# Will this change to a Trainium2 kernel pass its check?

The kernel runs 3 model parts in a row (ast, sdxl, stablelm) on the 8 cores of one Trainium2 chip. It is written with Tile and Bass and kept as a source tree under src/, which a build step joins into one file. The check builds it, runs it in the instruction-level simulator with the race detector on, and compares the outputs with a reference. The source before the change passes.

## The change

~~~diff
--- a/src/ast/layer.py
+++ b/src/ast/layer.py
@@ -4,7 +4,7 @@
 from src.common.attend import attend
 from src.common.consts import clear_qk, zero_row
 from src.common.dims import CORES, OWN
-def run(k, p, fillers, sdxl):
+def run(k, p, fillers, constants, sdxl):
     nc = k.nc
     clear_qk(k, p.Q, p.K, p.V)
     loaded = k.loaded("x", nc.vector)
@@ -15,7 +15,7 @@
         x = p.x_in if i == 0 else p.x
         qkv(k, p, i, x, [(x[:, a:z], tally, mark) for a, z, tally, mark in pieces], fillers.pop(0))
         p.ones = zero_row(k, p.Q)
-        attend(k, p, HEADS, window=26)
+        attend(k, p, HEADS, window=30, filler=constants if i == 0 else None)
         if i == 1:
             sdxl.load_wide(k, ("b_o",))
         pieces = out(k, p, i)
--- a/src/ast/plan.py
+++ b/src/ast/plan.py
@@ -7,7 +7,7 @@
 COLUMN_KEYS = ("g_a", "b_a", "b_q", "b_k", "g_m", "b_m", "b_up")
 WIDE_KEYS = ("b_v", "b_o", "b_down")
 def columns(k):
-    parts = [((key, i), k.ins[f"ast_{key}"][i, :]) for i in range(LAYERS) for key in COLUMN_KEYS]
+    parts = [(key, k.ins[f"ast_{key}"].rearrange("l n -> (l n)")) for key in COLUMN_KEYS]
     return Columns(k, "ast", KEPT + KEPT_PLAN["cols"][0], parts, SHARED + SHARED_PLAN["scratch"][0])
 def weights(k):
     out = []
--- a/src/common/arena.py
+++ b/src/common/arena.py
@@ -18,15 +18,15 @@
     recs=(27520, 64),
     onehot=(27584, 1024),
     nmc=(28608, 64),
-    nmcT=(28672, 576),
-    kvc=(29248, 832),
-    lm_tables=(30080, 512),
-    lm_cos=(30592, 672),
-    lm_sin=(31264, 672),
-    lm_masks=(31936, 512),
-    idle=(32448, 1024),
+    nmcT=(28672, 1152),
+    kvc=(29824, 832),
+    lm_tables=(30656, 512),
+    lm_cos=(31168, 672),
+    lm_sin=(31840, 672),
+    lm_masks=(32512, 512),
+    idle=(33024, 1024),
 )
-KEPT_BYTES = 33472
+KEPT_BYTES = 34048
 SHARED = KEPT + KEPT_BYTES
 SHARED_PLAN = dict(
     qT=(0, 1920),
@@ -45,7 +45,8 @@
     Vc=(35840, 3840),
     mem=(62208, 4096),
     memT=(51968, 4096),
-    PTc=(23296, 3840),
+    q2=(18688, 3840),
+    PTc=(22528, 3840),
     mix_tok=(27904, 2560),
     hT_all=(6400, 15360),
     sdxl_part=(21760, 15360),
--- a/src/common/attend.py
+++ b/src/common/attend.py
@@ -1,16 +1,18 @@
 from src.common.dims import ACTF, ALU, AXIS, BF16, HEAD, P, SCALE, UNIT
 from src.common.heads import mix_plan
 V_COLS = HEAD + 2
-def attend(k, p, heads, window):
+def attend(k, p, heads, window, filler=None):
     ex, nc = k.exchange, k.nc
     att = Attention(k, heads, p)
     k.stream.window(window, p.got["v"])
     def after_unit(u):
         k.dve.wait(nc.gpsimd, k.dve.at)
         ex.send("mix", mix_plan(heads, u, p.mixT, p.mix_in))
-    ready_qk = p.got["k"] + [p.got["q"], (k.pool, p.ones), (k.act, k.act.at)]
+    ready_qk = [p.got["k"], p.got["q"], (k.pool, p.ones), (k.act, k.act.at)]
     ex.sent("mix").wait(nc.vector, ex.sent("mix").at)
-    k.warm(14, k.arena.banks[7])
+    if filler:
+        filler()
+    k.warm(10, k.arena.banks[7])
     att.run(ready_qk, [p.got["v"]], after_unit)
     p.got["mix"] = ex.got("mix", 8 * heads.slots)
     nc.scalar.preload_act_table(ACTF.Gelu_apprx_tanh)
@@ -30,11 +32,12 @@
             tally.wait(nc.tensor, mark)
         last = len(self.h.units) - 1
         steps = [(u, tb, half) for u in range(last + 1) for tb in range(3) for half in range(2)]
-        def scores(n):
+        def scores(n, warm=0):
             for s in steps[:n]:
                 self.score(*s)
+                self.k.warm(warm, self.a_bank)
             del steps[:n]
-        scores(8)
+        scores(8, warm=1)
         self.row(0)
         lag = None
         for u in range(last + 1):
--- a/src/common/consts.py
+++ b/src/common/consts.py
@@ -12,9 +12,10 @@
 class Columns:
     def __init__(self, k, name, offset, parts, rows_at):
         self.k, self.name, self.parts, self.first = k, f"{name}_cols", parts, {}
-        total = 0
+        total, self.layer_cols = 0, {}
         for key, src in parts:
             self.first[key] = total
+            self.layer_cols[key] = src.shape[-1] // P // 2
             total += src.shape[-1] // P
         assert total <= P
         self.total = total
@@ -37,7 +38,8 @@
         for eng in (nc.vector, nc.scalar):
             k.dve.wait(eng, m)
     def get(self, key, start=0, n=1):
-        at = self.first[key] + start
+        key, layer = key if isinstance(key, tuple) else (key, 0)
+        at = self.first[key] + layer * self.layer_cols[key] + start
         return self.cols[:, at : at + n]
 def clear_qk(k, Q, K, V):
     nc = k.nc
--- a/src/common/core.py
+++ b/src/common/core.py
@@ -21,6 +21,8 @@
         self.idle_mark = self.dve.at
     def warm(self, n, bank):
         nc = self.nc
+        if not n:
+            return
         self.dve.wait(nc.tensor, self.idle_mark)
         bank.claim(nc.tensor)
         for _ in range(n):
--- a/src/common/qkv.py
+++ b/src/common/qkv.py
@@ -10,10 +10,6 @@
     for name, out, mine in (("k", p.kT, banks[0:2]), ("q", p.qT, banks[2:4])):
         channel_blocks(k, s, name, out, mine)
         plan = k_plan(s.heads, p.kT, p.K) if name == "k" else q_plan(s.heads, p.qT, p.Q)
-        if name == "k":
-            k.exchange.send(name, plan, ends=lambda d: f"k{d}")
-            p.got[name] = [k.exchange.got(f"k{d}", 1) for d in range(8)]
-            continue
         k.exchange.send(name, plan)
         p.got[name] = k.exchange.got(name, 8)
     for n, (entry, col, at, cols) in enumerate(s.pieces):
--- a/src/schedule.py
+++ b/src/schedule.py
@@ -25,7 +25,9 @@
     with section(k, "ast"):
         k.stream.add(stream_order(k, a, s, q))
         a.cols.load()
-        k.stream.window(31)
+        k.stream.window(2)
+        k.loaded("ast_cols", nc.sync)
+        k.stream.window(30)
         s.cols.load()
         q.cols.load()
         q.load_angles(k)
@@ -39,17 +41,18 @@
             memory.values(k, s)
         def warm():
             k.warm(8, k.arena.banks[5])
-        pieces = ast.run(k, a, [warm, warm, lambda: memory.turn(k, s), keys_values], s)
+        def constants():
+            s.cols.turn(k.arena.banks[5])
+            lm_plan.constants(k, q, *k.arena.banks[4:6])
+        pieces = ast.run(k, a, [warm, warm, lambda: memory.turn(k, s), keys_values], constants, s)
         ast.gather(k, a, y0_all)
         memory.send(k, s)
         s.load_wide(k, ("b_co", "b_down"))
     with section(k, "sdxl_attention", apart=(y0_all,)):
-        s.cols.turn(k.arena.banks[5])
         pieces = sdxl.attention(k, s, a.y0, pieces, a.x_mark)
         hand_over(k, y0_all, "y0", ranks=(0,))
     store(tc, outs[0], y0_all)
     with section(k, "sdxl"):
-        lm_plan.constants(k, q, *k.arena.banks[4:6])
         pieces = sdxl.rest(k, s, pieces)
     with section(k, "lm_heads", apart=(y1_all,)):
         lm.heads(k, q, pieces)
--- a/src/sdxl/cross_attention.py
+++ b/src/sdxl/cross_attention.py
@@ -1,93 +1,96 @@
 from src.common.dims import ACTF, ALU, AXIS, BF16, HEAD, OWN, P, SCALE
 from src.common.norm import layer_norm
-from src.common.qkv import Split, channel_blocks
+from src.common.proj import block_T
 from src.common.residual import project
-from src.sdxl.config import CHUNKS, EPS, HEADS, MEM, PIECES, WIDTH
-PARTS = ((0, 4), (4, 4), (8, 2))
-def sides(n):
-    return ((0, slice(0, HEAD), slice(0, n)), (1, slice(HEAD, P), slice(4, 4 + n)))
+from src.sdxl.config import CHUNKS, EPS, MEM, PIECES
+GROUPS = ((0, 4), (4, 4), (8, 2))
+V_COLS = HEAD + 1
 def queries(k, p, pieces):
-    cols = p.cols
+    nc, cols = k.nc, p.cols
     sources = [(p.x[:, a:z], tally, mark) for a, z, tally, mark in pieces]
     g, b = (lambda c: cols.get("g_c", c)), (lambda c: cols.get("b_c", c))
-    for tally, mark in layer_norm(k, p.x, sources, EPS, CHUNKS, g, b, k.arena.banks[6:8], on_act=3, filler=lambda: k.warm(8, k.arena.banks[5])):
-        tally.wait(k.nc.tensor, mark)
-    split = Split("sdxl", HEADS, CHUNKS, blocks=(("0", 5), ("1", 5)), pieces=PIECES)
-    k.exchange.sent("q").wait(k.nc.vector, k.exchange.sent("q").at)
-    channel_blocks(k, split, "cq", p.qT, k.arena.banks[0:2])
+    warm = lambda: k.warm(8, k.arena.banks[5])
+    for tally, mark in layer_norm(k, p.x, sources, EPS, CHUNKS, g, b, k.arena.banks[6:8], on_act=3, filler=warm):
+        tally.wait(nc.tensor, mark)
+    for half, bank in enumerate(k.arena.banks[0:2]):
+        w = k.stream.use(f"sdxl_cq{half}")
+        bank.claim(nc.tensor)
+        for j in range(5):
+            ins = block_T(k, bank.ap[:, j * OWN : (j + 1) * OWN], w, j * P, k.norm.hT, CHUNKS)
+        m = k.pe.tick(ins)
+        k.stream.release(f"sdxl_cq{half}", m)
+        k.pe.wait(nc.vector, m)
+        src = bank.ap[:, : 5 * OWN].rearrange("p (j n) -> p j n", j=5)
+        for side, rows in enumerate((slice(0, HEAD), slice(HEAD, P))):
+            k.dve.tick(nc.vector.tensor_copy(p.q2[rows, 5 * half : 5 * half + 5, side, :], src[rows]))
+        bank.give(k.dve)
     k.norm.hT_free = [(k.pe, k.pe.at)]
+    k.dve.wait(nc.tensor, k.dve.at)
 def scores(k, p, n):
     nc = k.nc
-    first, count = PARTS[n]
-    for side, rows, cols in sides(count):
-        bank = k.arena.banks[2 * (n % 2) + side]
-        bank.claim(nc.tensor)
-        for j in range(count):
-            out = bank.ap[:OWN, j * MEM : (j + 1) * MEM]
-            ins = nc.tensor.matmul(out, lhsT=p.qT[rows, first + j, :], rhs=p.KTc[rows, first + j, :], start=True, stop=True)
-        k.pe.wait(nc.vector, k.pe.tick(ins))
-        src = bank.ap[:OWN, : count * MEM].rearrange("t (j m) -> t j m", j=count)
-        k.dve.tick(nc.vector.tensor_reduce(p.nmc[:, n, cols], src, axis=AXIS.X, op=ALU.max, negate=True))
-        bank.give(k.dve)
+    bank = k.arena.banks[n % 2]
+    bank.claim(nc.tensor)
+    for j in range(4):
+        pair, side = 2 * n + j // 2, j % 2
+        ins = nc.tensor.matmul(bank.ap[:OWN, j * MEM : (j + 1) * MEM], lhsT=p.q2[:, pair, side, :], rhs=p.KTc[:, pair, :], start=True, stop=True)
+    k.pe.wait(nc.vector, k.pe.tick(ins))
+    src = bank.ap[:OWN].rearrange("t (j m) -> t j m", j=4)
+    k.dve.tick(nc.vector.tensor_reduce(p.nmc[:, 4 * n : 4 * n + 4], src, axis=AXIS.X, op=ALU.max, negate=True))
+    bank.give(k.dve)
     return k.dve.at
-def maxima(k, p, n, mark):
-    nc = k.nc
-    bank = k.arena.banks[7]
+def maxima(k, p, g, mark):
+    nc, bank = k.nc, k.arena.banks[7]
+    first, count = GROUPS[g]
     k.dve.wait(nc.tensor, mark)
     bank.claim(nc.tensor)
-    count = PARTS[n][1]
-    for _, rows, cols in sides(count):
-        out = bank.ap.bitcast(BF16)[rows.start : rows.start + count, :OWN]
-        ins = nc.tensor.transpose(out, p.nmc[:, n, cols], k.ident[:OWN, :OWN])
+    out = bank.ap.bitcast(BF16)[:count, : 2 * OWN]
+    for side in range(2):
+        src = p.nmc[:, 2 * first + side : 2 * (first + count) : 2]
+        ins = nc.tensor.transpose(out[:, side * OWN : (side + 1) * OWN], src, k.ident[:OWN, :OWN])
     k.pe.wait(nc.scalar, k.pe.tick(ins))
-    for _, rows, _ in sides(count):
-        part = slice(rows.start, rows.start + count)
-        k.act.tick(nc.scalar.copy(p.nmcT[part, n, :], bank.ap.bitcast(BF16)[part, :OWN]))
+    k.act.tick(nc.scalar.copy(p.nmcT[:count, g, :], out))
     bank.give(k.act)
     return k.act.at
-def probs(k, p, n, mark):
+def probs(k, p, g, mark):
     nc = k.nc
-    first, count = PARTS[n]
+    first, count = GROUPS[g]
     k.act.wait(nc.tensor, mark)
-    for side, rows, _ in sides(count):
-        bank = k.arena.banks[4 + side]
+    marks = []
+    for half in range(count // 2):
+        bank = k.arena.banks[2 + half]
         bank.claim(nc.tensor)
-        pick = slice(rows.start, rows.start + count)
-        for j in range(count):
-            out = bank.ap[:, j * OWN : (j + 1) * OWN]
-            nc.tensor.matmul(out, lhsT=p.KTc[rows, first + j, :], rhs=p.qT[rows, first + j, :], start=True, stop=False)
-            ins = nc.tensor.matmul(out, lhsT=p.onehot[pick, j, :], rhs=p.nmcT[pick, n, :], start=False, stop=True)
+        for j in range(2):
+            pair = first + 2 * half + j
+            out = bank.ap[:, j * 2 * OWN : (j + 1) * 2 * OWN]
+            nc.tensor.matmul(out, lhsT=p.KTc[:, pair, :], rhs=p.q2[:, pair].rearrange("p s n -> p (s n)"), start=True, stop=False)
+            ins = nc.tensor.matmul(out, lhsT=p.onehot[:, pair - first, :], rhs=p.nmcT[:, g, :], start=False, stop=True)
         k.pe.wait(nc.scalar, k.pe.tick(ins))
-        dst = p.PTc[:, 2 * first + side * count : 2 * first + (side + 1) * count, :]
-        src = bank.ap[:, : count * OWN].rearrange("r (j t) -> r j t", j=count)
-        k.act.tick(nc.scalar.activation(dst, src, ACTF.Exp, scale=SCALE))
+        dst = p.PTc[:, 2 * first + 4 * half : 2 * first + 4 * half + 4, :].rearrange("p h n -> p (h n)")
+        marks.append(k.act.tick(nc.scalar.activation(dst, bank.ap[:, : 4 * OWN], ACTF.Exp, scale=SCALE)))
         bank.give(k.act)
-    return k.act.at
-def values(k, p, n, mark):
+    return marks
+def values(k, p, g, marks):
     nc = k.nc
-    first, count = PARTS[n]
-    k.act.wait(nc.tensor, mark)
-    width = HEAD + 1
-    for side, _, _ in sides(count):
-        bank = k.arena.banks[2 * (n % 2) + side]
+    first, count = GROUPS[g]
+    for half in range(count // 2):
+        bank = k.arena.banks[4 + half]
+        k.act.wait(nc.tensor, marks[half])
         bank.claim(nc.tensor)
-        for j in range(count):
-            probs = p.PTc[:, 2 * first + side * count + j, :]
-            v = p.Vc[:, 2 * (first + j) + side, :width]
-            ins = nc.tensor.matmul(bank.ap[:OWN, j * width : (j + 1) * width], lhsT=probs, rhs=v, start=True, stop=True)
+        heads = slice(2 * first + 4 * half, 2 * first + 4 * half + 4)
+        for j in range(4):
+            h = heads.start + j
+            ins = nc.tensor.matmul(bank.ap[:OWN, j * V_COLS : (j + 1) * V_COLS], lhsT=p.PTc[:, h, :], rhs=p.Vc[:, h, :V_COLS], start=True, stop=True)
         k.pe.wait(nc.vector, k.pe.tick(ins))
-        src = bank.ap[:OWN, : count * width].rearrange("t (j e) -> t j e", j=count)
-        heads = slice(2 * first + side, 2 * (first + count), 2)
+        src = bank.ap[:OWN, : 4 * V_COLS].rearrange("t (j e) -> t j e", j=4)
         rec = p.rec[:, heads]
         k.dve.wait(nc.vector, k.dve.tick(nc.vector.reciprocal(rec, src[:, :, HEAD])))
-        wide = rec.unsqueeze(2).to_broadcast([OWN, count, HEAD])
+        wide = rec.unsqueeze(2).to_broadcast([OWN, 4, HEAD])
         k.dve.tick(nc.vector.tensor_tensor(p.mix_tok[:, heads, :], src[:, :, :HEAD], wide, op=ALU.mult))
         bank.give(k.dve)
     return k.dve.at
-def turn(k, p, n, mark):
-    nc = k.nc
-    first, count = PARTS[n]
-    bank = k.arena.banks[6]
+def turn(k, p, g, mark):
+    nc, bank = k.nc, k.arena.banks[6]
+    first, count = GROUPS[g]
     k.dve.wait(nc.tensor, mark)
     bank.claim(nc.tensor)
     out = bank.ap.bitcast(BF16)
@@ -100,27 +103,28 @@
     bank.give(k.act)
 def cross(k, p, pieces):
     nc = k.nc
+    k.pool.wait(nc.tensor, k.pool.at)
     queries(k, p, pieces)
-    k.loaded("sdxl_b_co", nc.vector)
-    xb_mark = k.dve.tick(nc.vector.tensor_tensor(p.xb[:], p.x[:], p.wide_of("b_co"), op=ALU.add))
-    k.dve.wait(nc.tensor, k.dve.at)
     tally, mark = p.got["memory"]
     tally.wait(nc.tensor, mark)
     k.exchange.sent("mix").wait(nc.vector, k.exchange.sent("mix").at)
     k.pe.wait(nc.scalar, k.pe.at)
-    marks = [scores(k, p, 0), scores(k, p, 1)]
-    rows = [maxima(k, p, 0, marks[0])]
+    marks = [scores(k, p, n) for n in range(4)]
+    rows = [maxima(k, p, 0, marks[1])]
+    marks.append(scores(k, p, 4))
     done = [probs(k, p, 0, rows[0])]
-    rows.append(maxima(k, p, 1, marks[1]))
-    marks.append(scores(k, p, 2))
+    rows.append(maxima(k, p, 1, marks[3]))
+    rows.append(maxima(k, p, 2, marks[4]))
     done.append(probs(k, p, 1, rows[1]))
-    rows.append(maxima(k, p, 2, marks[2]))
     m = values(k, p, 0, done[0])
     done.append(probs(k, p, 2, rows[2]))
     turn(k, p, 0, m)
     m = values(k, p, 1, done[1])
     turn(k, p, 1, m)
-    turn(k, p, 2, values(k, p, 2, done[2]))
+    m = values(k, p, 2, done[2])
+    k.loaded("sdxl_b_co", nc.vector)
+    xb_mark = k.dve.tick(nc.vector.tensor_tensor(p.xb[:], p.x[:], p.wide_of("b_co"), op=ALU.add))
+    turn(k, p, 2, m)
     k.act.wait(nc.tensor, k.act.at)
     return project(k, p, "sdxl_co", p.mix_in, CHUNKS, PIECES, k.arena.banks[0:4], xb_mark)
 
--- a/src/sdxl/layer.py
+++ b/src/sdxl/layer.py
@@ -1,6 +1,7 @@
 from src.common.attend import attend
 from src.common.consts import zero_row
 from src.common.dims import CORES, OWN
+from src.sdxl import memory
 from src.sdxl.config import HEADS
 from src.sdxl.cross_attention import cross
 from src.sdxl.mlp import mlp
@@ -10,6 +11,7 @@
     qkv(k, p, y0, pieces)
     p.ones = zero_row(k, p.Q)
     attend(k, p, HEADS, window=60)
+    memory.clear_q2(k, p)
     return out(k, p, y0)
 def rest(k, p, pieces):
     return mlp(k, p, cross(k, p, pieces))
--- a/src/sdxl/memory.py
+++ b/src/sdxl/memory.py
@@ -2,12 +2,18 @@
 from src.sdxl.config import CHUNKS, MEM, MEM_CHUNKS, OWN_KV
 def constants(k, p):
     nc = k.nc
-    k.pool.wait(nc.gpsimd, k.pool.at)
-    k.pool.tick(nc.gpsimd.memset(p.Vc[:, :, HEAD], 1.0))
-    for r in (0, HEAD):
-        src = k.ident[r : r + 4, r : r + 4].unsqueeze(2).to_broadcast([4, 4, P])
+    def pool(emit):
         k.pool.wait(nc.gpsimd, k.pool.at)
-        k.pool.tick(nc.gpsimd.tensor_copy(p.onehot[r : r + 4], src))
+        k.pool.tick(emit())
+    pool(lambda: nc.gpsimd.memset(p.Vc[:, :, HEAD], 1.0))
+    pool(lambda: nc.gpsimd.memset(p.nmcT[:], 0.0))
+    pool(lambda: nc.gpsimd.tensor_copy(p.onehot[:], k.ident[:, 0:4].unsqueeze(2).to_broadcast([P, 4, P])))
+def clear_q2(k, p):
+    nc = k.nc
+    k.pe.wait(nc.gpsimd, k.pe.at)
+    for side, rows in ((0, slice(HEAD, P)), (1, slice(0, HEAD))):
+        k.pool.wait(nc.gpsimd, k.pool.at)
+        k.pool.tick(nc.gpsimd.memset(p.q2[rows, :, side, :], 0.0))
 def turn(k, p):
     nc, banks, sums = k.nc, k.arena.banks, k.exchange.sent("sums")
     k.loaded("mem", nc.tensor)
--- a/src/sdxl/plan.py
+++ b/src/sdxl/plan.py
@@ -40,8 +40,9 @@
         self.KTc = a.shared("KTc", [P, CHUNKS, MEM], BF16)
         self.Vc = a.shared("Vc", [MEM, 2 * CHUNKS, HEAD + 2], BF16)
         self.onehot = a.kept("onehot", [P, 4, P], BF16)
-        self.nmc = a.kept("nmc", [OWN, 3, 8], BF16)
-        self.nmcT = a.kept("nmcT", [P, 3, OWN], BF16)
+        self.q2 = a.shared("q2", [P, CHUNKS, 2, OWN], BF16)
+        self.nmc = a.kept("nmc", [OWN, 2 * CHUNKS], BF16)
+        self.nmcT = a.kept("nmcT", [P, 3, 2 * OWN], BF16)
         self.PTc = a.shared("PTc", [P, 2 * CHUNKS, OWN], BF16)
         self.mix_tok = a.shared("mix_tok", [OWN, 2 * CHUNKS, HEAD], BF16)
         self.rec = a.kept("stats", [OWN, 2 * CHUNKS], F32, tag="sdxl_rec")
~~~

## Review

The diff moves PTc to offset 22528, adds q2 at 18688 and enlarges nmcT in src/common/arena.py. Which shared tiles overlap q2 and PTc in bytes?

~~~text
$ cat -n src/common/arena.py | sed -n '1,80p'
1	from src.common.dims import BANK, BF16, F32, P
2	from src.common.tally import Slot
3	RING = 91 * 1024
4	KEPT = RING
5	KEPT_PLAN = dict(
6	    ident=(0, 256),
7	    cols=(256, 1024),
8	    wide=(1280, 9216),
9	    x=(10496, 5120),
10	    xb=(15616, 5120),
11	    xn=(20736, 2560),
12	    hT=(23296, 1920),
13	    mix_in=(25216, 1920),
14	    stats=(27136, 192),
15	    small=(27328, 64),
16	    nm2=(27392, 64),
17	    nmb=(27456, 64),
18	    recs=(27520, 64),
19	    onehot=(27584, 1024),
20	    nmc=(28608, 64),
21	    nmcT=(28672, 576),
22	    kvc=(29248, 832),
23	    lm_tables=(30080, 512),
24	    lm_cos=(30592, 672),
25	    lm_sin=(31264, 672),
26	    lm_masks=(31936, 512),
27	    idle=(32448, 1024),
28	)
29	KEPT_BYTES = 33472
30	SHARED = KEPT + KEPT_BYTES
31	SHARED_PLAN = dict(
32	    qT=(0, 1920),
33	    kT=(1920, 1920),
34	    v=(3840, 2560),
35	    Q=(6400, 3840),
36	    K=(10240, 4608),
37	    V=(14848, 3840),
38	    PT0=(18688, 4608),
39	    PT1=(23296, 4608),
40	    mixT=(27904, 2304),
41	    mixn0=(30208, 384),
42	    mixn1=(30592, 384),
43	    scratch=(30976, 2304),
44	    KTc=(33280, 2560),
45	    Vc=(35840, 3840),
46	    mem=(62208, 4096),
47	    memT=(51968, 4096),
48	    PTc=(23296, 3840),
49	    mix_tok=(27904, 2560),
50	    hT_all=(6400, 15360),
51	    sdxl_part=(21760, 15360),
52	    ast_hT=(39680, 2304),
53	    ast_hid=(41984, 4608),
54	    ast_part=(46592, 1536),
55	    ast_sums=(48128, 1536),
56	    sums_in=(39680, 17920),
57	    hid=(57600, 7680),
58	    act0=(65280, 768),
59	    act1=(66048, 768),
60	    lm_hT=(0, 10752),
61	    lm_xres=(10752, 1536),
62	    lm_mix_all=(12288, 10240),
63	    lm_q=(22528, 1344),
64	    lm_k=(23872, 1344),
65	    lm_t0=(25216, 1344),
66	    lm_t1=(26560, 1344),
67	    lm_spun0=(27904, 1344),
68	    lm_spun1=(29248, 1344),
69	    lm_Q=(30592, 2688),
70	    lm_K=(33280, 2688),
71	    lm_PT0=(35968, 1920),
72	    lm_PT1=(37888, 1920),
73	    lm_V=(39808, 1600),
74	    lm_mix=(41408, 1536),
75	    lm_mixT=(42944, 1280),
76	    lm_vT=(44224, 1344),
77	    lm_x_odd=(45568, 2560),
78	    lm_y=(48128, 1536),
79	    lm_rows=(49664, 12288),
80	)
~~~

By src/common/arena.py lines 31-51 with the diff, q2 at 18688-22528 starts where V ends and shares bytes with PT0, hT_all (6400-21760) and sdxl_part (21760-37120); PTc at 22528 now also meets PT0. Who writes hT_all and sdxl_part, and can another core write there early?

~~~text
$ grep -rnE 'hT_all|sdxl_part|"PT0"|"PT1"|PT\[|\.q2|\.PTc|sums_in|ast_hT|\.idle\b|"idle"|mlp_gather|def shared|def kept' src
src/sdxl/mlp.py:55:    moves = [(p.part[q : q + n, chunk, :], p.sums_in[row : row + n, slot, :]) for row, n, chunk, q in runs]
src/sdxl/mlp.py:71:                ins = nc.tensor.matmul(bank.ap[:OWN, :cols], lhsT=k.ident[:OWN, :OWN], rhs=p.sums_in[:, s, part], start=False, stop=s == 3)
src/sdxl/plan.py:45:        self.PTc = a.shared("PTc", [P, 2 * CHUNKS, OWN], BF16)
src/sdxl/plan.py:48:        self.hT_all = a.shared("hT_all", [P, CORES, CHUNKS, OWN], BF16)
src/sdxl/plan.py:51:        self.part = a.shared("sdxl_part", [P, 6, WIDTH], BF16)
src/sdxl/plan.py:52:        self.sums_in = a.put("sums_in", [OWN, CORES, WIDTH], BF16, SHARED + SHARED_PLAN["sums_in"][0] - 2 * WIDTH)
src/sdxl/cross_attention.py:61:        dst = p.PTc[:, 2 * first + side * count : 2 * first + (side + 1) * count, :]
src/sdxl/cross_attention.py:75:            probs = p.PTc[:, 2 * first + side * count + j, :]
src/common/arena.py:50:    hT_all=(6400, 15360),
src/common/arena.py:51:    sdxl_part=(21760, 15360),
src/common/arena.py:52:    ast_hT=(39680, 2304),
src/common/arena.py:56:    sums_in=(39680, 17920),
src/common/arena.py:97:    def kept(self, name, shape, dtype, tag=None):
src/common/arena.py:100:    def shared(self, name, shape, dtype, tag=None):
src/common/core.py:16:        self.idle = self.arena.kept("idle", [P, 512], BF16)
src/common/core.py:20:        self.dve.tick(self.nc.vector.memset(self.idle[:], 0.0))
src/common/core.py:27:            nc.tensor.matmul(bank.ap, lhsT=self.idle[:, :P], rhs=self.idle[:], start=True, stop=True)
src/common/mlp.py:13:    out = p.hT_all[:, 0]
src/common/mlp.py:24:    to_slot = lambda me, to: [(src, p.hT_all[:, me ^ to].rearrange("p c n -> p (c n)"))]
src/common/mlp.py:56:                        rhs=p.hT_all[:, slots[0] : slots[-1] + 1, j, :],
src/common/attend.py:95:        pt = self.PT[u % 2]
src/common/attend.py:110:        pt, n = self.PT[u % 2], HEAD + 1
src/ast/mlp.py:42:    ex.send("sum", lambda me, to: [(p.part[:], p.sums_in[:])], distances=(1,))
src/ast/mlp.py:58:        ins = nc.tensor.matmul(bank.ap[:OWN, :cols], lhsT=k.ident[:OWN, :OWN], rhs=p.sums_in[:, part], start=False, stop=True)
src/ast/plan.py:25:        self.x_in = a.put("x_in", [OWN, WIDTH], BF16, SHARED + SHARED_PLAN["PT1"][0])
src/ast/plan.py:39:        self.hT_all = a.shared("ast_hT", [P, 2, CHUNKS, OWN], BF16)
src/ast/plan.py:43:        self.sums_in = a.shared("ast_sums", [OWN, WIDTH], BF16)
src/stablelm/inputs.py:30:    ex.send("lm_h", lambda me, to: [(src, p.hT_all[:, me].rearrange("p c n -> p (c n)"))] if me < SENDERS else [])
src/stablelm/plan.py:30:        self.hT_all = a.shared("lm_hT", [P, SENDERS, CHUNKS, OWN], BF16)
src/stablelm/attention.py:33:    pt = p.PT[h % 2]
src/stablelm/attention.py:49:    bank, pt = k.arena.banks[5 + h % 2], p.PT[h % 2]
src/stablelm/heads.py:9:            bank.ap[:, :PADDED].rearrange("p (r n) -> p r n", n=48), lhsT=w[:, c, b * P : (b + 1) * P], rhs=p.hT_all[:, :, c, :], start=c == 0, stop=c == CHUNKS - 1
~~~

src/common/mlp.py line 24 sends the local vector into slot me^to of hT_all on another core, so q2 may be overwritten by a core that runs ahead. Line 45 of src/sdxl/plan.py shows PTc, nothing yet on ordering. What waits precede that send in src/common/mlp.py, and does any wait involve the receiving core?

~~~text
$ cat -n src/common/mlp.py | sed -n '1,75p'
1	from src.common.dims import ACTF, ALU, OWN, P
2	from src.common.norm import layer_norm
3	class Mlp:
4	    def __init__(self, layer, chunks, blocks, gated, pieces, eps, gain, shift, bias, wide, groups, entry, window, on_act, lands_on=()):
5	        self.on_act, self.lands_on = on_act, lands_on
6	        self.layer, self.chunks, self.blocks, self.gated, self.pieces = layer, chunks, blocks, gated, pieces
7	        self.eps, self.gain, self.shift, self.bias, self.wide = eps, gain, shift, bias, wide
8	        self.groups, self.entry, self.window = groups, entry, window
9	        self.width = chunks * P
10	def share(k, p, c, pieces, filler=None):
11	    nc, ex = k.nc, k.exchange
12	    sources = [(p.x[:, a:z], tally, mark) for a, z, tally, mark in pieces]
13	    out = p.hT_all[:, 0]
14	    sent = ex.sent(c.groups[-1][1])
15	    for eng in (nc.vector, nc.scalar):
16	        sent.wait(eng, sent.at)
17	    p.h_ready = layer_norm(k, p.x, sources, c.eps, c.chunks, c.gain, c.shift, k.arena.banks[6:8], c.on_act, out=out, filler=filler)
18	    for tally, mark in p.h_ready:
19	        tally.wait(nc.gpsimd, mark)
20	    if c.lands_on:
21	        ex.drain(*c.lands_on)
22	    src = out.rearrange("p c n -> p (c n)")
23	    names = {s: name for slots, name in c.groups for s in slots if s}
24	    to_slot = lambda me, to: [(src, p.hT_all[:, me ^ to].rearrange("p c n -> p (c n)"))]
25	    ex.send(c.groups[-1][1], to_slot, distances=list(names), ends=lambda d: names[d])
26	    for slots, name in c.groups:
27	        p.got[name] = ex.got(name, sum(1 for s in slots if s))
28	def biased(k, p, c):
29	    k.loaded(c.wide[0], k.nc.vector)
30	    return k.dve.tick(k.nc.vector.tensor_tensor(p.xb[:, : c.width], p.x[:, : c.width], c.wide[1], op=ALU.add))
31	def hidden(k, p, c):
32	    nc, banks = k.nc, k.arena.banks
33	    unit = 0
34	    k.warm(5, banks[5])
35	    names = ("gate", "up") if c.gated else ("up",)
36	    for tally, mark in p.h_ready:
37	        tally.wait(nc.tensor, mark)
38	    for slots, got in c.groups:
39	        tally, mark = p.got[got]
40	        tally.wait(nc.tensor, mark)
41	        if slots is c.groups[-1][0]:
42	            k.stream.window(c.window, (tally, mark))
43	        n = len(slots)
44	        cols = slice(slots[0] * OWN, (slots[-1] + 1) * OWN)
45	        for m in range(c.blocks):
46	            out = p.hid[:, m, cols]
47	            for i, name in enumerate(names):
48	                bank = banks[(len(names) * unit + i) % 6]
49	                entry, block, last = c.entry(name, m)
50	                w = k.stream.use(entry)
51	                bank.claim(nc.tensor)
52	                for j in range(c.chunks):
53	                    ins = nc.tensor.matmul(
54	                        bank.ap[:, : n * OWN].rearrange("p (r n) -> p r n", r=n),
55	                        lhsT=w[:, j, block * P : (block + 1) * P],
56	                        rhs=p.hT_all[:, slots[0] : slots[-1] + 1, j, :],
57	                        start=j == 0,
58	                        stop=j == c.chunks - 1,
59	                    )
60	                mark = k.pe.tick(ins)
61	                if last and slots is c.groups[-1][0]:
62	                    k.stream.release(entry, mark)
63	                bias, src = c.bias(name, m), bank.ap[:, : n * OWN]
64	                if i == 0:
65	                    act = p.acts[unit % 2] if c.gated else None
66	                    k.pe.wait(nc.scalar, mark)
67	                    if c.gated:
68	                        act.claim(nc.scalar)
69	                    a = k.act.tick(nc.scalar.activation(act.ap[:, : n * OWN] if c.gated else out, src, ACTF.Gelu_apprx_tanh, bias=bias))
70	                    bank.give(k.act)
71	                else:
72	                    k.pe.wait(nc.vector, mark)
73	                    k.act.wait(nc.vector, a)
74	                    k.dve.tick(nc.vector.scalar_tensor_tensor(out, src, bias, act.ap[:, : n * OWN], ALU.add, ALU.mult))
75	                    bank.give(k.dve)
~~~

The same printed list names src/sdxl/mlp.py lines 55 and 71 as users of sums_in, and line 55 also of sdxl_part. What does the SDXL layer do before it sends its vector into hT_all, and does it wait there for the other cores to leave q2?

~~~text
$ cat -n src/sdxl/mlp.py | sed -n '1,80p'
1	from src.common.dims import ALU, CORES, OWN, P
2	from src.common.heads import token_runs
3	from src.common.mlp import Mlp, biased, hidden, share
4	from src.sdxl.config import CHUNKS, EPS, OWN_BLOCKS, PIECES
5	ORDER = (3, 4, 5, 0, 1, 2)
6	def mlp(k, p, pieces):
7	    cols = p.cols
8	    c = Mlp(
9	        "sdxl",
10	        CHUNKS,
11	        OWN_BLOCKS,
12	        gated=True,
13	        pieces=PIECES,
14	        eps=EPS,
15	        gain=lambda c: cols.get("g_m", c),
16	        shift=lambda c: cols.get("b_m", c),
17	        bias=lambda name, m: cols.get(f"b_{name}", m),
18	        wide=("sdxl_b_down", p.wide_of("b_down")),
19	        groups=(((0, 1), "pair"), ((2, 3), "die"), ((4, 5, 6, 7), "far")),
20	        entry=lambda name, m: (f"sdxl_{name}", m, m == OWN_BLOCKS - 1),
21	        window=60,
22	        on_act=3,
23	        lands_on=("q", "k", "v", "mix", "memory"),
24	    )
25	    share(k, p, c, pieces)
26	    xb_mark = biased(k, p, c)
27	    hidden(k, p, c)
28	    partial(k, p)
29	    return collect(k, p, xb_mark)
30	def partial(k, p):
31	    nc, banks = k.nc, k.arena.banks
32	    w = k.stream.use("sdxl_down")
33	    n = 0
34	    for tb in ORDER:
35	        for _, _, at, cols in PIECES:
36	            bank = banks[n % 6]
37	            bank.claim(nc.tensor)
38	            for m in range(OWN_BLOCKS):
39	                lhsT = p.hid[:, m, tb * P : (tb + 1) * P]
40	                ins = nc.tensor.matmul(bank.ap[:, :cols], lhsT=lhsT, rhs=w[:, m, at : at + cols], start=m == 0, stop=m == OWN_BLOCKS - 1)
41	            eng, tally = ((nc.vector, k.dve), (nc.scalar, k.act))[n % 2]
42	            k.pe.wait(eng, k.pe.tick(ins))
43	            dst, src = p.part[:, tb, at : at + cols], bank.ap[:, :cols]
44	            tally.tick(nc.vector.tensor_copy(dst, src) if tally is k.dve else nc.scalar.copy(dst, src))
45	            bank.give(tally)
46	            n += 1
47	        for slot in range(1, CORES):
48	            if (OWN * slot + OWN - 1) // P == tb:
49	                for tally in (k.dve, k.act):
50	                    tally.wait(nc.gpsimd, tally.at)
51	                send_slot(k, p, slot)
52	    k.stream.release("sdxl_down")
53	def send_slot(k, p, slot):
54	    runs = token_runs(0, at=OWN * slot)
55	    moves = [(p.part[q : q + n, chunk, :], p.sums_in[row : row + n, slot, :]) for row, n, chunk, q in runs]
56	    k.exchange.send("sums", lambda me, to: moves, distances=(slot,), ends=lambda d: "sums_far" if d > 3 else "sums_near")
57	def collect(k, p, xb_mark):
58	    nc, ex, out = k.nc, k.exchange, []
59	    far, near = ex.got("sums_far", 4), ex.got("sums_near", 3)
60	    for tally in (k.dve, k.act):
61	        tally.wait(nc.tensor, tally.at)
62	    banks = k.arena.banks[0:4]
63	    for first, slots, got in ((True, (4, 5, 6, 7), far), (False, (1, 2, 3), near)):
64	        got[0].wait(nc.tensor, got[1])
65	        for (_, _, at, cols), bank in zip(PIECES, banks):
66	            part = slice(at, at + cols)
67	            if first:
68	                bank.claim(nc.tensor)
69	                nc.tensor.matmul(bank.ap[:OWN, :cols], lhsT=k.ident[:OWN, :OWN], rhs=p.part[:OWN, 0, part], start=True, stop=False)
70	            for s in slots:
71	                ins = nc.tensor.matmul(bank.ap[:OWN, :cols], lhsT=k.ident[:OWN, :OWN], rhs=p.sums_in[:, s, part], start=False, stop=s == 3)
72	            if not first:
73	                k.pe.wait(nc.vector, k.pe.tick(ins))
74	                k.dve.wait(nc.vector, xb_mark)
75	                m = k.dve.tick(nc.vector.tensor_tensor(p.y1[:, part], bank.ap[:OWN, :cols], p.xb[:, part], op=ALU.add))
76	                bank.give(k.dve)
77	                out.append((at, at + cols, k.dve, m))
78	    p.x_mark = k.dve.at
79	    return out
~~~

src/sdxl/mlp.py lines 19-23 and src/common/mlp.py lines 18-25 show the send into slots 1-7 follows layer_norm ticks and ex.drain of q, k, v, mix and memory. These lines do not show what drain waits for. Where are drain, send, got and any barrier or clear defined and called?

~~~text
$ grep -rnE 'def (drain|send|got|sent|hand_over|section|barrier)|\.drain\(|barrier|ends=|apart|hand_over\(|\.send\(|\.clear\(|sem_clear' src
src/sdxl/layer.py:18:    k.exchange.send("y1", lambda me, to: [(p.y1[:, :], y1_all[me * OWN : (me + 1) * OWN, :])] if to == 0 else [])
src/sdxl/mlp.py:53:def send_slot(k, p, slot):
src/sdxl/mlp.py:56:    k.exchange.send("sums", lambda me, to: moves, distances=(slot,), ends=lambda d: "sums_far" if d > 3 else "sums_near")
src/sdxl/memory.py:55:def send(k, p):
src/sdxl/memory.py:57:    k.exchange.send("memory", lambda me, to: key_moves(p, me) + value_moves(p, me))
src/schedule.py:44:        memory.send(k, s)
src/schedule.py:46:    with section(k, "sdxl_attention", apart=(y0_all,)):
src/schedule.py:49:        hand_over(k, y0_all, "y0", ranks=(0,))
src/schedule.py:54:    with section(k, "lm_heads", apart=(y1_all,)):
src/schedule.py:57:        hand_over(k, y1_all, "y1", ranks=(0,))
src/schedule.py:59:    with section(k, "lm_attention", apart=q.rows):
src/schedule.py:62:            hand_over(k, q.rows[t], f"lm_y{t}", ranks=(0,))
src/schedule.py:63:        k.exchange.drain()
src/common/section.py:6:def section(k, name, apart=()):
src/common/section.py:8:    done = {(fin.sem, 1): [t[:] for t in k.arena.placed if t not in apart] + [k.arena.psum[:]] + [t[:] for t in k.dram if t not in apart]}
src/common/section.py:18:def hand_over(k, tensor, name, ranks=range(CORES)):
src/common/mlp.py:21:        ex.drain(*c.lands_on)
src/common/mlp.py:25:    ex.send(c.groups[-1][1], to_slot, distances=list(names), ends=lambda d: names[d])
src/common/exchange.py:14:    def sent(self, name):
src/common/exchange.py:18:    def send(self, name, plan, distances=range(CORES), ends=None):
src/common/exchange.py:50:    def got(self, name, senders):
src/common/exchange.py:52:    def drain(self, *names):
src/common/attend.py:10:        ex.send("mix", mix_plan(heads, u, p.mixT, p.mix_in))
src/common/qkv.py:14:            k.exchange.send(name, plan, ends=lambda d: f"k{d}")
src/common/qkv.py:17:        k.exchange.send(name, plan)
src/common/qkv.py:42:    k.exchange.send("v", v_plan(s.heads, p.v, p.V))
src/ast/layer.py:26:    k.exchange.send("y0", lambda me, to: [(p.y0[:, :], y0_all[me * OWN : (me + 1) * OWN, :])] if to == 0 else [])
src/ast/mlp.py:42:    ex.send("sum", lambda me, to: [(p.part[:], p.sums_in[:])], distances=(1,))
src/stablelm/output.py:7:    ex.send("lm_mix", lambda me, to: [(src, p.mix_all[:, me].rearrange("p b n -> p (b n)"))])
src/stablelm/output.py:26:        ex.send(f"lm_y{t}", lambda me, to: [(p.y[:n, t, :], dst(me))] if to == 0 else [])
src/stablelm/layer.py:10:    ex.drain()
src/stablelm/inputs.py:30:    ex.send("lm_h", lambda me, to: [(src, p.hT_all[:, me].rearrange("p c n -> p (c n)"))] if me < SENDERS else [])
src/stablelm/inputs.py:47:    ex.send("lm_x", plan)
~~~

drain is src/common/exchange.py line 52 and send is line 18; the list shows no barrier besides these and the section of src/common/section.py. Hazards open: remote hT_all write over q2, shared k/q/mix counts, merged k tally, nmcT and onehot widths, order of banks and constants. What do send, got and drain count and order?

~~~text
$ cat -n src/common/exchange.py | sed -n '1,75p'
1	from concourse import bass
2	from src.common.chip import ARMS, ENGINES, FAR, NEAR, place_of, rank_of
3	from src.common.dims import CORES
4	from src.common.tally import Tally
5	PORTS = 32
6	class Exchange:
7	    def __init__(self, k):
8	        self.k, self.nc = k, k.nc
9	        self.arrivals, self.departures = {}, {}
10	    def arrived(self, name):
11	        if name not in self.arrivals:
12	            self.arrivals[name] = Tally(self.k.tc, f"arrived_{name}")
13	        return self.arrivals[name]
14	    def sent(self, name):
15	        if name not in self.departures:
16	            self.departures[name] = Tally(self.k.tc, f"sent_{name}")
17	        return self.departures[name]
18	    def send(self, name, plan, distances=range(CORES), ends=None):
19	        ends = ends or (lambda d: name)
20	        for d in distances:
21	            self.arrived(ends(d))
22	        counts, idle = set(), []
23	        for arm in self.nc.gpsimd.switch_core_id(n=ARMS):
24	            me = rank_of(arm)
25	            transfers = []
26	            for mask, group in ((NEAR, range(0, 4)), (FAR, range(4, 8))):
27	                pieces = []
28	                for d in group:
29	                    if d not in distances:
30	                        continue
31	                    moves = plan(me, me ^ d)
32	                    end = dict(write_sem=self.arrived(ends(d)).sem, **place_of(arm, me ^ d))
33	                    moves = [m for src, dst in moves for m in cut(src, dst)]
34	                    if mask == FAR:
35	                        moves = moves[len(moves) // 2 :] + moves[: len(moves) // 2]
36	                    pieces += [([src], [bass.Dst(dst, **end)]) for src, dst in moves]
37	                if pieces:
38	                    transfers.append(bass.RemoteDMATransfer(dma_engine_mask=mask, pieces=pieces))
39	            if transfers:
40	                self.nc.gpsimd.remote_dma_fused(transfers, local_sem=self.sent(name).sem)
41	                counts.add(ENGINES * len(transfers))
42	            else:
43	                idle.append(rank_of(arm))
44	        assert len(counts) == 1, (name, counts)
45	        if idle:
46	            for arm in self.nc.gpsimd.switch_core_id(n=ARMS):
47	                if rank_of(arm) in idle:
48	                    self.nc.gpsimd.sem_inc(self.sent(name).sem, max(counts))
49	        self.sent(name).expect(counts.pop())
50	    def got(self, name, senders):
51	        return self.arrived(name), self.arrived(name).expect(ENGINES * senders)
52	    def drain(self, *names):
53	        for name, tally in self.departures.items():
54	            if not names or name in names:
55	                tally.wait(self.nc.gpsimd, tally.at)
56	def cut(src, dst):
57	    side = dst if "SB" in str(dst.space) else src
58	    first, n = side.start_partition(), side.shape[0]
59	    edges = [0] + [e for e in range(1, n) if (first + e) % PORTS == 0] + [n]
60	    return [(src[a:z], dst[a:z]) for a, z in zip(edges, edges[1:])]
~~~

The printed list puts section at src/common/section.py line 6, with a done mapping over the placed tiles that are not in apart, and src/schedule.py opens a section named sdxl before rest. Does the section entry or exit order one core against another, which could protect q2 from hT_all?

~~~text
$ cat -n src/common/section.py | sed -n '1,40p'
1	from contextlib import contextmanager
2	from src.common.dims import CORES
3	from src.common.chip import ARMS, rank_of
4	from src.common.tally import Tally
5	@contextmanager
6	def section(k, name, apart=()):
7	    fin = Tally(k.tc, f"done_{name}")
8	    done = {(fin.sem, 1): [t[:] for t in k.arena.placed if t not in apart] + [k.arena.psum[:]] + [t[:] for t in k.dram if t not in apart]}
9	    k.section_done = done
10	    with k.tc.tile_critical(name=name, done=done):
11	        pool = k.nc.gpsimd
12	        for t in k.arena.placed + k.dram:
13	            pool.clobber_nop([pool.lower_ap(t[:])])
14	        yield
15	        for tally in (k.pe, k.act, k.dve, k.pool):
16	            tally.wait(pool, tally.at)
17	        pool.sem_inc(fin.sem, 1)
18	def hand_over(k, tensor, name, ranks=range(CORES)):
19	    nc, arrived = k.nc, k.exchange.arrived(name)
20	    fin = Tally(k.tc, f"handed_{name}")
21	    for arm in nc.gpsimd.switch_core_id(n=ARMS):
22	        if rank_of(arm) in ranks:
23	            nc.gpsimd.wait_ge(arrived.sem, arrived.at)
24	    nc.gpsimd.sem_inc(fin.sem, 1)
25	    k.section_done[fin.sem, 1] = [tensor[:]]
~~~

src/schedule.py is the file whose hunks move lm_plan.constants and s.cols.turn and add a load wait on nc.sync. What does src/schedule.py run between the mix exchange, the sdxl section and the later sends, as written before the change?

~~~text
$ cat -n src/schedule.py | sed -n '1,66p'
1	from concourse import mybir
2	from src.ast import layer as ast
3	from src.ast import plan as ast_plan
4	from src.common.chip import rank_of
5	from src.common.consts import identity
6	from src.common.core import Core
7	from src.common.dims import TOKENS
8	from src.common.norm import NormBuffers
9	from src.common.section import hand_over, section
10	from src.sdxl import layer as sdxl
11	from src.sdxl import memory
12	from src.sdxl import plan as sdxl_plan
13	from src.stablelm import layer as lm
14	from src.stablelm import plan as lm_plan
15	from src.stablelm.config import BLOCKS
16	def run(tc, ins, outs):
17	    nc = tc.nc
18	    k = Core(tc, ins, outs)
19	    k.norm = NormBuffers(k)
20	    y0_all = k.dram_tensor("y0_all", [TOKENS, 768])
21	    y1_all = k.dram_tensor("y1_all", [TOKENS, 1280])
22	    a = ast_plan.Plan(k)
23	    s = sdxl_plan.Plan(k, a)
24	    q = lm_plan.Plan(k, s)
25	    with section(k, "ast"):
26	        k.stream.add(stream_order(k, a, s, q))
27	        a.cols.load()
28	        k.stream.window(31)
29	        s.cols.load()
30	        q.cols.load()
31	        q.load_angles(k)
32	        q.load_table(k)
33	        k.start_warm()
34	        identity(k)
35	        k.norm.start(k)
36	        memory.constants(k, s)
37	        def keys_values():
38	            memory.keys(k, s)
39	            memory.values(k, s)
40	        def warm():
41	            k.warm(8, k.arena.banks[5])
42	        pieces = ast.run(k, a, [warm, warm, lambda: memory.turn(k, s), keys_values], s)
43	        ast.gather(k, a, y0_all)
44	        memory.send(k, s)
45	        s.load_wide(k, ("b_co", "b_down"))
46	    with section(k, "sdxl_attention", apart=(y0_all,)):
47	        s.cols.turn(k.arena.banks[5])
48	        pieces = sdxl.attention(k, s, a.y0, pieces, a.x_mark)
49	        hand_over(k, y0_all, "y0", ranks=(0,))
50	    store(tc, outs[0], y0_all)
51	    with section(k, "sdxl"):
52	        lm_plan.constants(k, q, *k.arena.banks[4:6])
53	        pieces = sdxl.rest(k, s, pieces)
54	    with section(k, "lm_heads", apart=(y1_all,)):
55	        lm.heads(k, q, pieces)
56	        sdxl.gather(k, s, y1_all)
57	        hand_over(k, y1_all, "y1", ranks=(0,))
58	    store(tc, outs[1], y1_all)
59	    with section(k, "lm_attention", apart=q.rows):
60	        lm.rest(k, q)
61	        for t in range(3):
62	            hand_over(k, q.rows[t], f"lm_y{t}", ranks=(0,))
63	        k.exchange.drain()
64	    for (first, n), rows in zip(BLOCKS, q.rows):
65	        store(tc, outs[2][first : first + n, :], rows)
66	    print("loads outside the windows:", k.stream.late)
~~~

drain (src/common/exchange.py lines 52-55) waits on local departures, sections (src/common/section.py lines 12-17) are local and hand_over waits at listed ranks, so none orders slot 6 or 7 against another core's q2. The other moved work is lm_plan.constants: where do it and the Columns keys sit, and who uses got k and the scores banks?

~~~text
$ grep -rnE 'def constants|cols\.get\(|Columns\(|\.got\["|a_bank|def (turn|load|load_table|load_angles)|CORES =|OWN =|CHUNKS =|LAYERS =' src
src/sdxl/self_attention.py:17:        lambda c: cols.get("g_a", c),
src/sdxl/self_attention.py:18:        lambda c: cols.get("b_a", c),
src/sdxl/self_attention.py:34:    tally, mark = p.got["mix"]
src/sdxl/config.py:3:CHUNKS = 10
src/sdxl/config.py:7:MEM_CHUNKS = 16
src/sdxl/mlp.py:15:        gain=lambda c: cols.get("g_m", c),
src/sdxl/mlp.py:16:        shift=lambda c: cols.get("b_m", c),
src/sdxl/mlp.py:17:        bias=lambda name, m: cols.get(f"b_{name}", m),
src/sdxl/plan.py:57:        return Columns(k, "sdxl", KEPT + KEPT_PLAN["cols"][0] + 480, parts, SHARED + SHARED_PLAN["scratch"][0] + 256)
src/sdxl/plan.py:63:    def load_wide(self, k, keys):
src/sdxl/memory.py:3:def constants(k, p):
src/sdxl/memory.py:11:def turn(k, p):
src/sdxl/memory.py:58:    p.got["memory"] = k.exchange.got("memory", 8)
src/sdxl/cross_attention.py:12:    g, b = (lambda c: cols.get("g_c", c)), (lambda c: cols.get("b_c", c))
src/sdxl/cross_attention.py:87:def turn(k, p, n, mark):
src/sdxl/cross_attention.py:107:    tally, mark = p.got["memory"]
src/common/dims.py:3:CORES = 8
src/common/dims.py:5:OWN = TOKENS // CORES
src/common/core.py:36:    def loaded(self, name, *engines):
src/common/consts.py:23:    def load(self):
src/common/consts.py:27:    def turn(self, bank):
src/common/attend.py:7:    k.stream.window(window, p.got["v"])
src/common/attend.py:11:    ready_qk = p.got["k"] + [p.got["q"], (k.pool, p.ones), (k.act, k.act.at)]
src/common/attend.py:14:    att.run(ready_qk, [p.got["v"]], after_unit)
src/common/attend.py:15:    p.got["mix"] = ex.got("mix", 8 * heads.slots)
src/common/attend.py:23:        self.s_banks, self.t_banks, self.a_bank, self.r_bank = b[0:2], [b[2:4], b[4:6]], b[6], b[7]
src/common/attend.py:108:            self.a_bank.claim(nc.tensor)
src/common/attend.py:115:                    self.a_bank.ap[:, tb * n : (tb + 1) * n],
src/common/attend.py:126:        sums = self.a_bank.ap[:, : 3 * n].rearrange("t (b n) -> t b n", b=3)
src/common/attend.py:132:        self.a_bank.give(k.dve)
src/common/attend.py:134:    def turn(self, u):
src/common/qkv.py:43:    p.got["v"] = k.exchange.got("v", 8)
src/ast/config.py:2:LAYERS = 2
src/ast/config.py:4:CHUNKS = 6
src/ast/mlp.py:13:        gain=lambda c: cols.get(("g_m", i), c),
src/ast/mlp.py:14:        shift=lambda c: cols.get(("b_m", i), c),
src/ast/mlp.py:15:        bias=lambda name, m: cols.get(("b_up", i), m),
src/ast/mlp.py:18:        entry=lambda name, m: (f"ast{i}_up{m // CHUNKS}", m % CHUNKS, m % CHUNKS == CHUNKS - 1),
src/ast/mlp.py:43:    p.got["sum"] = ex.got("sum", 1)
src/ast/mlp.py:53:    tally, mark = p.got["sum"]
(62 lines in all)
~~~

src/stablelm/plan.py appeared in the printed grep with lm_hT at line 30 and holds the plan that src/schedule.py imports as lm_plan. Moving its constants into the first attention raises the question of scratch: which tiles do its constants read and write, and do they share bytes with Q, K, V or PT0?

~~~text
$ cat -n src/stablelm/plan.py | sed -n '1,80p'
1	import numpy as np
2	from src.common.arena import KEPT, KEPT_PLAN, SHARED, SHARED_PLAN
3	from src.common.consts import Columns
4	from src.common.dims import ALU, BF16, CORES, F32, HEAD, P
5	from src.common.stream import Entry, rows
6	from src.common.tally import Slot, Tally
7	from src.stablelm.config import CHUNKS, HEADS, NEVER, OWN, OWN_COLS, PADDED, POSITIONS, ROTARY, SENDERS, WIDTH, Y_WIDTH
8	COLUMN_KEYS = ("g_a", "b_a", "b_q", "b_k", "b_v")
9	def weights(k):
10	    return [Entry(f"lm_{key}", rows(k.ins[f"stablelm_w_{key}"], 0, CHUNKS), CHUNKS, OWN_COLS) for key in ("k", "q", "v", "o")]
11	def tables():
12	    t = np.zeros((P, 2 * P), np.float32)
13	    for m in range(P):
14	        e = m % HEAD
15	        if e < ROTARY:
16	            t[m + ROTARY, m] = -1.0
17	        elif e < 2 * ROTARY:
18	            t[m - ROTARY, m] = 1.0
19	        t[e % ROTARY if e < 2 * ROTARY else ROTARY, P + m] = 1.0
20	    return t
21	class Plan:
22	    def __init__(self, k, sdxl):
23	        a = k.arena
24	        self.got, self.y1 = sdxl.got, sdxl.y1
25	        self.cols = self.columns(k)
26	        self.tables = a.kept("lm_tables", [P, 2 * P], BF16)
27	        self.cos, self.sin = a.kept("lm_cos", [P, PADDED], BF16), a.kept("lm_sin", [P, PADDED], BF16)
28	        self.masks = a.kept("lm_masks", [P, 2, P], BF16)
29	        self.hT = a.kept("hT", [P, CHUNKS, OWN], BF16, tag="lm_hT_own")
30	        self.hT_all = a.shared("lm_hT", [P, SENDERS, CHUNKS, OWN], BF16)
31	        self.mix_all = a.shared("lm_mix_all", [P, CORES, 2, POSITIONS], BF16)
32	        self.xres = a.shared("lm_xres", [P, 3, OWN_COLS], BF16)
33	        self.raw = {n: a.shared(f"lm_{n}", [P, 2, PADDED], BF16) for n in ("q", "k")}
34	        self.turned = [a.shared(f"lm_t{i}", [P, PADDED], F32) for i in range(2)]
35	        self.spun = [a.shared(f"lm_spun{i}", [P, PADDED], F32) for i in range(2)]
36	        self.Q, self.K = (a.shared(n, [P, HEADS, PADDED], BF16) for n in ("lm_Q", "lm_K"))
37	        self.vT = a.shared("lm_vT", [P, 2, PADDED], BF16)
38	        self.V = a.shared("lm_V", [P, 3, HEADS, HEAD + 2], BF16)
39	        self.mix = a.shared("lm_mix", [P, 3, HEADS, HEAD], BF16)
40	        self.PT = [Slot(a.shared(f"lm_PT{i}", [P, 3, POSITIONS], BF16)[:]) for i in range(2)]
41	        self.mixT = a.shared("lm_mixT", [P, 2, POSITIONS], BF16)
42	        self.x_odd = a.shared("lm_x_odd", [OWN, Y_WIDTH], BF16)
43	        self.y = a.shared("lm_y", [P, 3, OWN_COLS], BF16)
44	        _, self.nmb, self.recs = sdxl.maxima
45	        at = SHARED + SHARED_PLAN["lm_rows"][0]
46	        self.rows = [a.put(f"lm_rows{t}", [P, WIDTH], BF16, at + 2 * WIDTH * t) for t in range(3)]
47	        scratch = SHARED + SHARED_PLAN["scratch"][0] + 768
48	        self.angles = a.put("lm_angles", [P, 2, 3, ROTARY], BF16, scratch)
49	        self.anglesT = a.put("lm_anglesT", [32, 2, POSITIONS], BF16, scratch + 192)
50	    def columns(self, k):
51	        parts = [(key, k.ins[f"stablelm_{key}"][:]) for key in COLUMN_KEYS]
52	        return Columns(k, "lm", KEPT + KEPT_PLAN["cols"][0] + 768, parts, SHARED + SHARED_PLAN["scratch"][0] + 512)
53	    def load_angles(self, k):
54	        queue = k.nc.scalar
55	        for i, key in enumerate(("cos", "sin")):
56	            src = k.ins[f"stablelm_{key}"]
57	            k.side("lm_angles", self.angles[:, i, 0:2, :], src[0 : 2 * P, :].rearrange("(c p) f -> p c f", p=P), queue)
58	            k.side("lm_angles", self.angles[: POSITIONS - 2 * P, i, 2, :], src[2 * P :, :], queue)
59	    def load_table(self, k):
60	        table = k.nc.inline_tensor(tables(), name="lm_table")
61	        k.loads["lm_table"] = Tally(k.tc, "load_lm_table")
62	        k.loads["lm_table"].tick(k.nc.gpsimd.dma_start(out=self.tables[:], in_=table[:]), 16)
63	def constants(k, p, bank_a, bank_b):
64	    nc, pool = k.nc, nc_pool(k)
65	    p.cols.turn(bank_a)
66	    k.loaded("lm_angles", nc.tensor)
67	    k.loaded("lm_table", nc.tensor)
68	    for i in range(2):
69	        bank = bank_b
70	        bank.claim(nc.tensor)
71	        out = bank.ap.bitcast(BF16)
72	        for c in range(3):
73	            n = min(P, POSITIONS - c * P)
74	            ins = nc.tensor.transpose(out[:ROTARY, c * P : c * P + n], p.angles[:n, i, c, :], k.ident[:n, :n])
75	        k.pe.wait(nc.vector, k.pe.tick(ins))
76	        if i == 0:
77	            m = k.dve.tick(nc.vector.memset(p.anglesT[:], 1.0))
78	            k.dve.wait(nc.vector, m)
79	        m = k.dve.tick(nc.vector.tensor_copy(p.anglesT[:ROTARY, i, :], out[:ROTARY, :POSITIONS]))
80	        bank.give(k.dve)
~~~

The printed list gives hT_all and sdxl_part in src/sdxl/plan.py at lines 48 and 51, and the diff adds q2 beside PTc. The exact shapes decide whether slots 6 and 7 meet q2. What are the offsets, shapes and column row positions in src/sdxl/plan.py?

~~~text
$ cat -n src/sdxl/plan.py | sed -n '1,75p'
1	from src.common.arena import KEPT, KEPT_PLAN, SHARED, SHARED_PLAN
2	from src.common.consts import Columns
3	from src.common.dims import BF16, CORES, F32, HEAD, OWN, P, TOKENS, UNIT
4	from src.common.stream import Entry, Side, rows
5	from src.common.tally import Slot
6	from src.sdxl.config import CHUNKS, MEM, MEM_CHUNKS, OWN_BLOCKS, OWN_HIDDEN, OWN_KV, WIDTH
7	COLUMN_KEYS = ("g_a", "b_a", "g_c", "b_c", "g_m", "b_m", "b_gate", "b_up")
8	WIDE_KEYS = ("b_o", "b_co", "b_down")
9	def halves(k, key):
10	    w = k.ins[f"sdxl_w_{key}"]
11	    return [Entry(f"sdxl_{key}{i}", rows(w, 0, CHUNKS, 640 * i, 640), CHUNKS, 640) for i in range(2)]
12	def memory_weights(k):
13	    return [Entry(f"sdxl_{key}", rows(k.ins[f"sdxl_w_{key}"], 0, MEM_CHUNKS), MEM_CHUNKS, OWN_KV) for key in ("ck", "cv")]
14	def weights(k):
15	    out = []
16	    for key in ("k", "q", "v", "o", "cq", "co"):
17	        out += halves(k, key)
18	    for key in ("gate", "up"):
19	        out.append(Entry(f"sdxl_{key}", rows(k.ins[f"sdxl_w_{key}"], 0, CHUNKS), CHUNKS, OWN_HIDDEN))
20	    out.append(Entry("sdxl_down", rows(k.ins["sdxl_w_down"], 0, OWN_BLOCKS), OWN_BLOCKS, WIDTH))
21	    return out
22	class Plan:
23	    def __init__(self, k, ast):
24	        a = k.arena
25	        self.got = ast.got
26	        self.cols = self.columns(k)
27	        self.x = a.kept("x", [OWN, WIDTH], F32, tag="sdxl_x")
28	        self.xb = a.kept("xb", [OWN, WIDTH], F32, tag="sdxl_xb")
29	        self.y1 = a.kept("x", [OWN, WIDTH], BF16, tag="sdxl_y1")
30	        self.wide = a.kept("wide", [OWN, len(WIDE_KEYS), WIDTH], BF16, tag="sdxl_wide")
31	        self.qT, self.kT = (a.shared(n, [P, CHUNKS, OWN], BF16, tag=f"sdxl_{n}") for n in ("qT", "kT"))
32	        self.v = a.shared("v", [OWN, WIDTH], BF16, tag="sdxl_v")
33	        self.Q, self.K, self.V, self.PT, self.mixn, self.mix_in = ast.Q, ast.K, ast.V, ast.PT, ast.mixn, ast.mix_in
34	        self.maxima = ast.maxima
35	        self.mixT = a.shared("mixT", [P, 3 * UNIT], BF16, tag="sdxl_mixT")
36	        self.mem = a.shared("mem", [MEM, MEM_CHUNKS * P], BF16)
37	        self.memT = a.shared("memT", [P, MEM_CHUNKS, MEM], BF16)
38	        self.k_own = a.kept("kvc", [P, 2, MEM], BF16, tag="k_own")
39	        self.v_own = a.put("v_own", [MEM, OWN_KV], BF16, KEPT + KEPT_PLAN["kvc"][0] + 512)
40	        self.KTc = a.shared("KTc", [P, CHUNKS, MEM], BF16)
41	        self.Vc = a.shared("Vc", [MEM, 2 * CHUNKS, HEAD + 2], BF16)
42	        self.onehot = a.kept("onehot", [P, 4, P], BF16)
43	        self.nmc = a.kept("nmc", [OWN, 3, 8], BF16)
44	        self.nmcT = a.kept("nmcT", [P, 3, OWN], BF16)
45	        self.PTc = a.shared("PTc", [P, 2 * CHUNKS, OWN], BF16)
46	        self.mix_tok = a.shared("mix_tok", [OWN, 2 * CHUNKS, HEAD], BF16)
47	        self.rec = a.kept("stats", [OWN, 2 * CHUNKS], F32, tag="sdxl_rec")
48	        self.hT_all = a.shared("hT_all", [P, CORES, CHUNKS, OWN], BF16)
49	        self.acts = [Slot(a.shared(f"act{i}", [P, UNIT], BF16)[:]) for i in range(2)]
50	        self.hid = a.shared("hid", [P, OWN_BLOCKS, TOKENS], BF16)
51	        self.part = a.shared("sdxl_part", [P, 6, WIDTH], BF16)
52	        self.sums_in = a.put("sums_in", [OWN, CORES, WIDTH], BF16, SHARED + SHARED_PLAN["sums_in"][0] - 2 * WIDTH)
53	    def wide_of(self, key):
54	        return self.wide[:, WIDE_KEYS.index(key), :]
55	    def columns(self, k):
56	        parts = [(key, k.ins[f"sdxl_{key}"][:]) for key in COLUMN_KEYS]
57	        return Columns(k, "sdxl", KEPT + KEPT_PLAN["cols"][0] + 480, parts, SHARED + SHARED_PLAN["scratch"][0] + 256)
58	    def early_items(self, k):
59	        return [
60	            Side("mem", lambda: k.side("mem", self.mem[:], k.ins["sdxl_mem"][:, :]), 4096),
61	            *memory_weights(k),
62	        ]
63	    def load_wide(self, k, keys):
64	        k.dve.wait(k.nc.sync, k.dve.at)
65	        for key in keys:
66	            k.side(f"sdxl_{key}", self.wide_of(key), k.ins[f"sdxl_{key}"][:].partition_broadcast(OWN))
~~~

lm_plan keeps angles in scratch, clear of Q, K, PT0 (src/stablelm/plan.py lines 47-49); Columns were in the list but its body is unread, so the bank order stays open. Slots of hT_all are 1920 bytes, so slots 6 and 7 meet q2. Does the detector documentation flag unordered remote writes against local reads?

~~~text
$ grep -rnE '[Rr]ace|happens.before|vector clock' docs
(library or docs, not printed)
~~~

The docs lines did not show how the race detector treats an unordered remote write; src/common/exchange.py, section.py and mlp.py show that q2 lacks an order across cores. Column turning, the early constants' banks and the extra warm claims were not read to the end and stay open. Does the check report the overlap of hT_all and q2 as a race?

## Verdict

1. The change puts the zero-padded cross-attention queries in q2 at shared bytes 18688-22528. clear_q2 and queries write them after self-attention, and the tensor engine reads them in scores and probs.
2. hT_all is at 6400, 15360 bytes long, eight slots of 1920 (arena.py line 50; sdxl/plan.py line 48). Slot 6 is 17920-19840 and slot 7 is 19840-21760, so both meet q2. Before, cross-attention read qT at 0-1920 and PTc at 23296, outside hT_all.
3. share in common/mlp.py line 24 writes slot me^to on another core. Line 21 drains q, k, v, mix and memory, but exchange.py lines 52-55 wait for the core's own departures. Arrived mix data proves that a peer computed its attention, which covered Q, K, V and PT0. It does not prove that the peer finished probs, which now reads q2 after that mix.
4. section.py waits on local tallies, and hand_over waits for y0 at rank 0. The send list shows no exchange between mix and this send that reports the end of q2 reads. A faster core may overwrite slots 6 and 7 in a slower core's q2: a data race, the heaviest risk.
5. The single k count needs all eight senders, as q does. lm_angles lies in scratch, away from Q and K. Local sdxl_part writes follow the q2 reads.
6. Still open: Columns.load, the sync wait on ast_cols, bank claims by warm; each likely harmless.

Forecast: data race.

## The check

~~~text
tile_stack_ast_sdxl_stablelm.py: 37 modules, 1995 lines
E   concourse.bass_interp.WorkerRaceCondition: Worker process crashed during simulation: 1 (exit code 1), 2 (exit code 1), 3 (exit code 1), 4 (exit code 1), 6 (exit code 1), 7 (exit code 1), 8 (exit code 1)
E   Worker 1 raised bass_rust.RaceCondition: Multi-core race on timed_kernel/hT_all_150: prior op issued by core 0, current op issued by core 7 (detected on core 0)
E   WRITE(timed_kernel/hT_all_150) without proper synchronization with prior op READ(timed_kernel/q2_144) which is core 0 PE instruction #1454, but this WRITE is only synchronized with core 0 PE instructions through #1281.
E   Prior Instruction I-9912 :  PE Matmult out=[dt.float32@psum_set+768:[[4096, 96], [1, 128]]] in=[dt.bfloat16@timed_kernel/KTc_141_set+384:[[1280, 128], [1, 128]], dt.bfloat16@timed_kernel/q2_144_set+576:[[1920, 128], [1, 96]]] start_tensor_calc=True stop_tensor_calc=True tile_size=(128, 128) tile_position=(0, 0)  layer=timed_kernel
E   Current Instruction I-10154 :  PL RemoteDMAHostgenTriggerAnt out=[dt.bfloat16@timed_kernel/hT_all_150_set+960:[[7680, 32], [1, 960]], dt.bfloat16@timed_kernel/hT_all_150_set+246720:[[7680, 32], [1, 960]], dt.bfloat16@timed_kernel/hT_all_150_set+492480:[[7680, 32], [1, 960]], dt.bfloat16@timed_kernel/hT_all_150_set+738240:[[7680, 32], [1, 960]], dt.bfloat16@timed_kernel/hT_all_150_set+1920:[[7680, 32], [1, 960]], dt.bfloat16@timed_kernel/hT_all_150_set+247680:[[7680, 32], [1, 960]], dt.bfloat16@timed_kernel/hT_all_150_set+493440:[[7680, 32], [1, 960]], dt.bfloat16@timed_kernel/hT_all_150_set+739200:[[7680, 32], [1, 960]], dt.bfloat16@timed_kernel/hT_all_150_set+2880:[[7680, 32], [1, 960]], dt.bfloat16@timed_kernel/hT_all_150_set+248640:[[7680, 32], [1, 960]], dt.bfloat16@timed_kernel/hT_all_150_set+494400:[[7680, 32], [1, 960]], dt.bfloat16@timed_kernel/hT_all_150_set+740160:[[7680, 32], [1, 960]], dt.bfloat16@timed_kernel/hT_all_150_set+495360:[[7680, 32], [1, 960]], dt.bfloat16@timed_kernel/hT_all_150_set+741120:[[7680, 32], [1, 960]], dt.bfloat16@timed_kernel/hT_all_150_set+384
E   Prior READ AP: PhysicalAccessPattern(ap=[[1920, 128], [1, 96]], offset=576, dtype=dt.bfloat16, dynamic_ap_info=None, memref='timed_kernel/q2_144', memsetref='timed_kernel/q2_144_set', shape_register=None, bass_ap=None)
E   Current WRITE AP: PhysicalAccessPattern(ap=[[7680, 32], [1, 960]], offset=252480, dtype=dt.bfloat16, dynamic_ap_info=None, memref='timed_kernel/hT_all_150', memsetref='timed_kernel/hT_all_150_set', shape_register=None, bass_ap=None)
E   Shadow view of prior READ:1890
E   Shadow view of current WRITE:2096
E   Prior Instruction Traceback:
E     File "test_sim_stack_ast_sdxl_stablelm.py", line 1161, in test_tile_stack_ast_sdxl_stablelm
E       _rtest()
E     File "test_sim_stack_ast_sdxl_stablelm.py", line 867, in test_tile_stack_ast_sdxl_stablelm
E       _ret = tile_stack_ast_sdxl_stablelm_kernel(tc, ins, outs)
E     File "src/main.py:25, in tile_stack_ast_sdxl_stablelm_kernel
E       schedule__run(tc, ins, outs)
E     File "src/schedule.py:56, in schedule__run
E       pieces = sdxl_layer__rest(k, s, pieces)
E     File "src/sdxl/layer.py:17, in sdxl_layer__rest
E       return sdxl_mlp__mlp(k, p, sdxl_cross_attention__cross(k, p, pieces))
E     File "src/sdxl/cross_attention.py:112, in sdxl_cross_attention__cross
E       marks = [sdxl_cross_attention__scores(k, p, n) for n in range(4)]
E     File "src/sdxl/cross_attention.py:35, in sdxl_cross_attention__scores
E       ins = nc.tensor.matmul(bank.ap[:common_dims__OWN, j * sdxl_config__MEM : (j + 1) * sdxl_config__MEM], lhsT=p.q2[:, pair, side, :], rhs=p.KTc[:, pair, :], start=True, stop=True)
E   Current Instruction Traceback:
E     File "test_sim_stack_ast_sdxl_stablelm.py", line 1161, in test_tile_stack_ast_sdxl_stablelm
E       _rtest()
E     File "test_sim_stack_ast_sdxl_stablelm.py", line 867, in test_tile_stack_ast_sdxl_stablelm
E       _ret = tile_stack_ast_sdxl_stablelm_kernel(tc, ins, outs)
E     File "src/main.py:25, in tile_stack_ast_sdxl_stablelm_kernel
E       schedule__run(tc, ins, outs)
E     File "src/schedule.py:56, in schedule__run
E       pieces = sdxl_layer__rest(k, s, pieces)
E     File "src/sdxl/layer.py:17, in sdxl_layer__rest
E       return sdxl_mlp__mlp(k, p, sdxl_cross_attention__cross(k, p, pieces))
E     File "src/sdxl/mlp.py:25, in sdxl_mlp__mlp
E       common_mlp__share(k, p, c, pieces)
E     File "src/common/mlp.py:25, in common_mlp__share
E       ex.send(c.groups[-1][1], to_slot, distances=list(names), ends=lambda d: names[d])
E     File "src/common/exchange.py:40, in send
E       self.nc.gpsimd.remote_dma_fused(transfers, local_sem=self.sent(name).sem)
E     File "concourse/bass.py", line 778, in checked
E   (The other workers' errors are in this exception's `raised`, and on stderr.)
1 failed
~~~

## Finding the cause

The check answered that it is a data race: worker 1 reports core 7's RemoteDMA into hT_all against core 0's q2 read. Bytes 57600-61440, the front of hid in src/common/arena.py line 58, look like a candidate home for q2. Which tiles of every plan are placed by put or by explicit SHARED offsets, and do any lie there?

~~~text
$ grep -rnE '\.put\(|SHARED|q2|"hid"|\.hid\b' src
src/sdxl/layer.py:14:    memory.clear_q2(k, p)
src/sdxl/mlp.py:39:                lhsT = p.hid[:, m, tb * P : (tb + 1) * P]
src/sdxl/plan.py:1:from src.common.arena import KEPT, KEPT_PLAN, SHARED, SHARED_PLAN
src/sdxl/plan.py:39:        self.v_own = a.put("v_own", [MEM, OWN_KV], BF16, KEPT + KEPT_PLAN["kvc"][0] + 512)
src/sdxl/plan.py:43:        self.q2 = a.shared("q2", [P, CHUNKS, 2, OWN], BF16)
src/sdxl/plan.py:51:        self.hid = a.shared("hid", [P, OWN_BLOCKS, TOKENS], BF16)
src/sdxl/plan.py:53:        self.sums_in = a.put("sums_in", [OWN, CORES, WIDTH], BF16, SHARED + SHARED_PLAN["sums_in"][0] - 2 * WIDTH)
src/sdxl/plan.py:58:        return Columns(k, "sdxl", KEPT + KEPT_PLAN["cols"][0] + 480, parts, SHARED + SHARED_PLAN["scratch"][0] + 256)
src/sdxl/memory.py:11:def clear_q2(k, p):
src/sdxl/memory.py:16:        k.pool.tick(nc.gpsimd.memset(p.q2[rows, :, side, :], 0.0))
src/sdxl/cross_attention.py:25:            k.dve.tick(nc.vector.tensor_copy(p.q2[rows, 5 * half : 5 * half + 5, side, :], src[rows]))
src/sdxl/cross_attention.py:35:        ins = nc.tensor.matmul(bank.ap[:OWN, j * MEM : (j + 1) * MEM], lhsT=p.q2[:, pair, side, :], rhs=p.KTc[:, pair, :], start=True, stop=True)
src/sdxl/cross_attention.py:65:            nc.tensor.matmul(out, lhsT=p.KTc[:, pair, :], rhs=p.q2[:, pair].rearrange("p s n -> p (s n)"), start=True, stop=False)
src/common/arena.py:30:SHARED = KEPT + KEPT_BYTES
src/common/arena.py:31:SHARED_PLAN = dict(
src/common/arena.py:48:    q2=(18688, 3840),
src/common/arena.py:82:SHARED_BYTES = 66816
src/common/arena.py:83:TOTAL = SHARED + SHARED_BYTES
src/common/arena.py:91:        self.ring = self.put("ring", [P, RING // 2], BF16, 0)
src/common/arena.py:102:        off, size = SHARED_PLAN[name]
src/common/arena.py:103:        return self._fit(tag or name, shape, dtype, SHARED + off, size)
src/common/arena.py:109:        return self.put(name, shape, dtype, offset)
src/common/mlp.py:46:            out = p.hid[:, m, cols]
src/common/consts.py:22:        self.rows = k.arena.put(f"{name}_rows", [P, P], BF16, rows_at)
src/common/consts.py:23:        self.cols = k.arena.put(f"{name}_cols", [P, total], F32, offset)
src/ast/mlp.py:30:        lhsT = p.hid[:, m, group * OWN : (group + 1) * OWN]
src/ast/plan.py:2:from src.common.arena import KEPT, KEPT_PLAN, SHARED, SHARED_PLAN
src/ast/plan.py:11:    return Columns(k, "ast", KEPT + KEPT_PLAN["cols"][0], parts, SHARED + SHARED_PLAN["scratch"][0])
src/ast/plan.py:25:        self.x_in = a.put("x_in", [OWN, WIDTH], BF16, SHARED + SHARED_PLAN["PT1"][0])
src/ast/plan.py:28:        self.y0 = a.put("ast_y0", [OWN, WIDTH], BF16, KEPT + KEPT_PLAN["x"][0] + 3072)
src/ast/plan.py:40:        self.hid = a.shared("ast_hid", [P, OWN_BLOCKS, 2 * OWN], BF16)
src/stablelm/plan.py:2:from src.common.arena import KEPT, KEPT_PLAN, SHARED, SHARED_PLAN
src/stablelm/plan.py:45:        at = SHARED + SHARED_PLAN["lm_rows"][0]
src/stablelm/plan.py:46:        self.rows = [a.put(f"lm_rows{t}", [P, WIDTH], BF16, at + 2 * WIDTH * t) for t in range(3)]
src/stablelm/plan.py:47:        scratch = SHARED + SHARED_PLAN["scratch"][0] + 768
src/stablelm/plan.py:48:        self.angles = a.put("lm_angles", [P, 2, 3, ROTARY], BF16, scratch)
src/stablelm/plan.py:49:        self.anglesT = a.put("lm_anglesT", [32, 2, POSITIONS], BF16, scratch + 192)
src/stablelm/plan.py:52:        return Columns(k, "lm", KEPT + KEPT_PLAN["cols"][0] + 768, parts, SHARED + SHARED_PLAN["scratch"][0] + 512)
~~~

The failing report names PE Matmult I-9912 of src/sdxl/cross_attention.py line 35 and the remote send of src/common/exchange.py line 40. The home of a tile depends on the placement code after the plan tables. What do the lines after the plan tables in src/common/arena.py do with an offset, and do they bound the total?

~~~text
$ cat -n src/common/arena.py | sed -n '44,120p'
44	    KTc=(33280, 2560),
45	    Vc=(35840, 3840),
46	    mem=(62208, 4096),
47	    memT=(51968, 4096),
48	    q2=(18688, 3840),
49	    PTc=(22528, 3840),
50	    mix_tok=(27904, 2560),
51	    hT_all=(6400, 15360),
52	    sdxl_part=(21760, 15360),
53	    ast_hT=(39680, 2304),
54	    ast_hid=(41984, 4608),
55	    ast_part=(46592, 1536),
56	    ast_sums=(48128, 1536),
57	    sums_in=(39680, 17920),
58	    hid=(57600, 7680),
59	    act0=(65280, 768),
60	    act1=(66048, 768),
61	    lm_hT=(0, 10752),
62	    lm_xres=(10752, 1536),
63	    lm_mix_all=(12288, 10240),
64	    lm_q=(22528, 1344),
65	    lm_k=(23872, 1344),
66	    lm_t0=(25216, 1344),
67	    lm_t1=(26560, 1344),
68	    lm_spun0=(27904, 1344),
69	    lm_spun1=(29248, 1344),
70	    lm_Q=(30592, 2688),
71	    lm_K=(33280, 2688),
72	    lm_PT0=(35968, 1920),
73	    lm_PT1=(37888, 1920),
74	    lm_V=(39808, 1600),
75	    lm_mix=(41408, 1536),
76	    lm_mixT=(42944, 1280),
77	    lm_vT=(44224, 1344),
78	    lm_x_odd=(45568, 2560),
79	    lm_y=(48128, 1536),
80	    lm_rows=(49664, 12288),
81	)
82	SHARED_BYTES = 66816
83	TOTAL = SHARED + SHARED_BYTES
84	class Arena:
85	    def __init__(self, nc):
86	        self.nc = nc
87	        base = nc.alloc_sbuf_tensor("arena", [P, TOTAL // 4], F32)
88	        self.start = nc.sbuf_base - TOTAL if nc.sbuf_base >= TOTAL else 0
89	        self.base = base
90	        self.placed = []
91	        self.ring = self.put("ring", [P, RING // 2], BF16, 0)
92	        self.psum = nc.alloc_psum_tensor("psum", [P, 8, BANK], F32)
93	        self.banks = [Slot(self.psum[:, i, :]) for i in range(8)]
94	    def put(self, name, shape, dtype, offset):
95	        t = self.nc.alloc_sbuf_tensor_at(name, list(shape), dtype, offset=self.start + offset)
96	        self.placed.append(t)
97	        return t
98	    def kept(self, name, shape, dtype, tag=None):
99	        off, size = KEPT_PLAN[name]
100	        return self._fit(tag or name, shape, dtype, KEPT + off, size)
101	    def shared(self, name, shape, dtype, tag=None):
102	        off, size = SHARED_PLAN[name]
103	        return self._fit(tag or name, shape, dtype, SHARED + off, size)
104	    def _fit(self, name, shape, dtype, offset, size):
105	        need = (2 if dtype == BF16 else 4)
106	        for n in shape[1:]:
107	            need *= n
108	        assert need <= size, (name, shape, need, size)
109	        return self.put(name, shape, dtype, offset)
~~~

The printed message puts the overwritten read in scores of the cross layer, and the tiles mem and memT of src/common/arena.py lines 46-47 sit near the candidate bytes. When does src/sdxl/memory.py read and write them, and where does clear_q2 stand?

~~~text
$ cat -n src/sdxl/memory.py | sed -n '1,70p'
1	from src.common.dims import BF16, HEAD, P
2	from src.sdxl.config import CHUNKS, MEM, MEM_CHUNKS, OWN_KV
3	def constants(k, p):
4	    nc = k.nc
5	    def pool(emit):
6	        k.pool.wait(nc.gpsimd, k.pool.at)
7	        k.pool.tick(emit())
8	    pool(lambda: nc.gpsimd.memset(p.Vc[:, :, HEAD], 1.0))
9	    pool(lambda: nc.gpsimd.memset(p.nmcT[:], 0.0))
10	    pool(lambda: nc.gpsimd.tensor_copy(p.onehot[:], k.ident[:, 0:4].unsqueeze(2).to_broadcast([P, 4, P])))
11	def clear_q2(k, p):
12	    nc = k.nc
13	    k.pe.wait(nc.gpsimd, k.pe.at)
14	    for side, rows in ((0, slice(HEAD, P)), (1, slice(0, HEAD))):
15	        k.pool.wait(nc.gpsimd, k.pool.at)
16	        k.pool.tick(nc.gpsimd.memset(p.q2[rows, :, side, :], 0.0))
17	def turn(k, p):
18	    nc, banks, sums = k.nc, k.arena.banks, k.exchange.sent("sums")
19	    k.loaded("mem", nc.tensor)
20	    sums.wait(nc.scalar, sums.at)
21	    for h in range(2):
22	        bank = banks[4 + h]
23	        bank.claim(nc.tensor)
24	        out = bank.ap.bitcast(BF16)
25	        for j in range(8):
26	            c = 8 * h + j
27	            ins = nc.tensor.transpose(out[:, j * P : (j + 1) * P], p.mem[:, c * P : (c + 1) * P], k.ident[:])
28	        k.pe.wait(nc.scalar, k.pe.tick(ins))
29	        dst = p.memT[:, 8 * h : 8 * h + 8, :]
30	        k.act.tick(nc.scalar.copy(dst, out.rearrange("p (c m) -> p c m", c=8)))
31	        bank.give(k.act)
32	    p.memT_mark = k.act.at
33	def keys(k, p):
34	    nc, bank = k.nc, k.arena.banks[4]
35	    w = k.stream.use("sdxl_ck")
36	    k.act.wait(nc.tensor, p.memT_mark)
37	    bank.claim(nc.tensor)
38	    for rows, col in ((P, 0), (OWN_KV - P, P)):
39	        for c in range(MEM_CHUNKS):
40	            ins = nc.tensor.matmul(
41	                bank.ap[:rows, col : col + MEM], lhsT=w[:, c, col : col + rows], rhs=p.memT[:, c, :], start=c == 0, stop=c == MEM_CHUNKS - 1
42	            )
43	    m = k.pe.tick(ins)
44	    k.stream.release("sdxl_ck", m)
45	    k.pe.wait(nc.scalar, m)
46	    k.act.tick(nc.scalar.copy(p.k_own[:, 0, :], bank.ap[:, :MEM]))
47	    k.act.tick(nc.scalar.copy(p.k_own[: OWN_KV - P, 1, :], bank.ap[: OWN_KV - P, MEM : 2 * MEM]))
48	    bank.give(k.act)
49	def values(k, p):
50	    nc, bank = k.nc, k.arena.banks[5]
51	    w = k.stream.use("sdxl_cv")
52	    bank.claim(nc.tensor)
53	    for c in range(MEM_CHUNKS):
54	        ins = nc.tensor.matmul(bank.ap[:, :OWN_KV], lhsT=p.memT[:, c, :], rhs=w[:, c, :], start=c == 0, stop=c == MEM_CHUNKS - 1)
55	    m = k.pe.tick(ins)
56	    k.stream.release("sdxl_cv", m)
57	    k.pe.wait(nc.scalar, m)
58	    k.act.tick(nc.scalar.copy(p.v_own[:], bank.ap[:, :OWN_KV]))
59	    bank.give(k.act)
60	    p.v_own_mark = k.act.at
61	def send(k, p):
62	    k.act.wait(k.nc.gpsimd, p.v_own_mark)
63	    k.exchange.send("memory", lambda me, to: key_moves(p, me) + value_moves(p, me))
64	    p.got["memory"] = k.exchange.got("memory", 8)
65	def cuts(start, count, *steps):
66	    edges = {0, count}
67	    for origin, step in steps:
68	        edges |= {e for e in range(1, count) if (start + e - origin) % step == 0}
69	    edges = sorted(edges)
70	    return [(a, b - a) for a, b in zip(edges, edges[1:])]
~~~

The placement lines show no explicit put between 57600 and 61440 before hid, apart from lm_rows from the later lm section; sums_in ends at 39680 - 2560 + 20480 = 57600, and mem starts at 62208. Does the check pass with q2 at the front of hid, which this layer's own engines fill after the cross layer?

The message names core 7's RemoteDMA write of hT_all, issued from src/common/mlp.py line 25, against core 0's tensor-engine read of q2 in src/sdxl/cross_attention.py line 35. The changed line q2=(18688, 3840) in src/common/arena.py puts q2 into bytes 18688-22528, while hT_all ends at 6400 + 15360 = 21760, so slots 6 and 7 meet it. The sender passes ex.drain and sends once its own layer_norm is done. The cure puts q2 at 57600, the front of hid, which only common/mlp.py line 46 names as its output among the SDXL lines printed; its writers wait for later matmul ticks of the same core's tensor engine.

~~~diff
--- a/src/common/arena.py
+++ b/src/common/arena.py
@@ -45,7 +45,7 @@
     Vc=(35840, 3840),
     mem=(62208, 4096),
     memT=(51968, 4096),
-    q2=(18688, 3840),
+    q2=(57600, 3840),
     PTc=(22528, 3840),
     mix_tok=(27904, 2560),
     hT_all=(6400, 15360),
~~~

The race between hT_all and q2 should go away and the kernel likely passes with outputs matching the reference. The remaining doubt is in unread code: the early columns turn and the extra warm claims.

~~~text
tile_stack_ast_sdxl_stablelm.py: 37 modules, 1995 lines
Relative error of output 0 in the simulator: 3.789e-03
Relative error of output 1 in the simulator: 4.638e-03
Relative error of output 2 in the simulator: 4.653e-03
1 passed
~~~

## Why

The change placed q2 at shared bytes 18688-22528 in src/common/arena.py, while hT_all covers 6400-21760, so q2 met its slots 6 and 7. In src/common/mlp.py, share sends each core's normalised vector into slot me^to of hT_all on the others; the ex.drain before that send waits on the sender's own departures, which do not show that a receiver has finished scores or probs. The race detector reported core 7's write to hT_all against core 0's read of q2: the write was ordered only through PE instruction 1281, the read was 1454. Moving q2 to 57600, the single edit, made the check pass. In these runs, the version with q2 partly inside hT_all failed, and the versions whose cross-attention tiles lay outside hT_all, which other cores write without waiting for cross-attention reads, held.

Read before the verdict: src/common/arena.py:1-80, src/common/mlp.py:1-75, src/sdxl/mlp.py:1-80, src/common/exchange.py:1-75, src/common/section.py:1-40, src/schedule.py:1-66, src/stablelm/plan.py:1-80, src/sdxl/plan.py:1-75.
